# Will this change to a Trainium2 kernel pass its check?

The kernel runs 3 model parts in a row (vith, stable3, phimoe) on the 8 cores of one Trainium2 chip. It is written with Tile and Bass and kept as a source tree under src/, which a build step joins into one file. The check builds it, runs it in the instruction-level simulator with the race detector on, and compares the outputs with a reference. The source before the change passes.

## The change

~~~diff
--- a/src/phimoe/config.py
+++ b/src/phimoe/config.py
@@ -7,6 +7,6 @@
 EPS = 1e-6
 BLOCKS, BLOCK = 4, 512
 SIDE = 64
-SLOTS = 16
+SLOTS = 64
 PASSES = 4
 
--- a/src/schedule.py
+++ b/src/schedule.py
@@ -49,11 +49,12 @@
     run(s.bias_row())
     fold = s.fold()
     weave(v.mlp("A"), {1: [v.rows("B")], 4: [some(fold, 3)]})
+    v.gather(1)
     r.open("s_xA", "v_gotmB", "s_xB")
     loads = m.loads()
     load(loads + m.expert_loads(0), r["v_gotmA"])
     picks = s.picks()
-    weave(v.mlp("B"), {-1: [fold, fold], 1: [some(picks, 1)], 4: [s.hand_over("A", lambda: v.out("A") or v.y["A"])]})
+    weave(v.mlp("B"), {-1: [fold, fold], 1: [some(picks, 1)], 3: [s.hand_over("A", lambda: v.out("A") or v.y["A"])]})
     c = v.mlp("C")
     weave(some(c, 5), {-1: [picks], 0: [m.vectors]})
     run(fold, picks)
--- a/src/vith/plan.py
+++ b/src/vith/plan.py
@@ -18,7 +18,7 @@
     }
 for p, rows, mlp, end, opened, out in (("A", 1, 2, 3, 0, 4), ("B", 2, 4, 5, 3, 6), ("C", 2, 5, 8, 8, 9)):
     PLAN |= {
-        f"v_h{p}": ((P, 10, 32), BF16, rows, rows + 1),
+        f"v_h{p}": ((P, 10, 32), BF16, rows, 4 if p == "C" else rows + 1),
         f"v_hT{p}": ((P, 8, 10, 32), BF16, 0, end),
         f"v_hid{p}": ((P, 5, 2, P), BF16, mlp, end),
         f"v_part{p}": ((P, 2, 1280), BF16, mlp, end + 1),
--- a/src/vith/stages.py
+++ b/src/vith/stages.py
@@ -28,12 +28,14 @@
         for out in rows.attention_out(cx, g, cx.rounds[f"v_goto{g}"], self.own[g], self.t, cx.blocks[g]):
             yield
         self.x1[g], h = out
-        pairs = [p for p, (group, _) in C.PAIRS.items() if group == g]
-        mine = [cx.arena.tile(f"v_h{p}") for p in pairs]
-        turned(cx, h, cx.blocks[g], C.BLOCK, self.t["g_m"], self.t["b_m"], [m[:] for m in mine])
-        for p, m in zip(pairs, mine):
-            cx.rounds.now.gather(f"v_hT{p}", [(cx.rounds[f"v_hT{p}"][:], m[:])], "R p k n -> S p R k n")
+        self.pairs = [p for p, (group, _) in C.PAIRS.items() if group == g]
+        self.mine = [cx.arena.tile(f"v_h{p}") for p in self.pairs]
+        turned(cx, h, cx.blocks[g], C.BLOCK, self.t["g_m"], self.t["b_m"], [m[:] for m in self.mine])
+        self.gather(0)
         yield
+    def gather(self, i):
+        p, r = self.pairs[i], self.cx.rounds
+        r.now.gather(f"v_hT{p}", [(r[f"v_hT{p}"][:], self.mine[i][:])], "R p k n -> S p R k n")
     def mlp(self, p):
         cx = self.cx
         part = cx.arena.tile(f"v_part{p}")
~~~

## Review

The diff moves the gather of v_hTC behind a new call v.gather(1) in src/schedule.py, moves hand_over of A from key 4 to key 3, and raises SLOTS to 64. What stands around these calls in the schedule, and in which order do the rounds open?

~~~text
$ cat -n src/schedule.py | sed -n '1,80p'
1	import concourse.bass as bass
2	from src.common.arena import Arena
3	from src.common.base import P, ROWS
4	from src.common.context import Context
5	from src.common.matmul import warm
6	from src.common.order import run, some, weave
7	from src.common.outputs import store
8	from src.common.pipe import Pipe
9	from src.common.rounds import Rounds
10	from src.common.rows import Blocks
11	from src.common.stream import Stream
12	from src.phimoe import config as M
13	from src.phimoe.plan import PLAN as P_PLAN
14	from src.phimoe.stages import Phimoe
15	from src.stable3 import config as S
16	from src.stable3.plan import PLAN as S_PLAN
17	from src.stable3.stages import Stable3
18	from src.vith import config as V
19	from src.vith.plan import PLAN as V_PLAN
20	from src.vith.stages import Vith
21	LIMIT = 163000
22	SEED = 33581
23	DRAMS = {f"y0{p}": (2 * P, V.WIDTH) for p in V.PAIRS} | {f"y1{g}": (2 * P, S.WIDTH) for g in S.GROUPS} | {"y2": (2 * P, M.WIDTH)}
24	def program(tc, ins, outs):
25	    cx = Context(tc, ins, outs)
26	    cx.arena = Arena(cx, V_PLAN | S_PLAN | P_PLAN, LIMIT, SEED)
27	    cx.stream, cx.pipe, cx.rounds = Stream(cx), Pipe(cx, "pipe"), Rounds(cx, DRAMS)
28	    with tc.manual_schedule():
29	        order(cx)
30	    cx.close()
31	def start(cx, v, s, m):
32	    first, rest = v.loads()
33	    cx.stream.load(first + m.gate_loads() + rest + s.loads())
34	    cx.pid = cx.nc.sync.partition_id()
35	    cx.pid_rows = bass.ds(cx.pid * ROWS, ROWS)
36	    v.own_rows()
37	    cx.rounds.open("v_gotoA", "v_gotoB", "v_hTA", "v_hTB", "v_hTC", "v_gotmA")
38	    cx.blocks = {g: Blocks(cx, V.BLOCKS, n, V.PAIR_ROWS, f"v_{g}") for g, n in V.ROWS_OF.items()}
39	    cx.blocks["out"] = Blocks(cx, S.BLOCKS, P // S.BLOCKS, ROWS, "s")
40	    steps = v.qkv()
41	    warm(cx, 20)
42	    finish = [lambda b=b: b.finish(cx) for b in cx.blocks.values()]
43	    weave(steps, {2: [m.routes()], 6: finish[:1], 7: finish[1:2], 8: [finish[2], *v.vectors()]})
44	def order(cx):
45	    v, s, m = Vith(cx), Stable3(cx), Phimoe(cx)
46	    load, r = cx.stream.load, cx.rounds
47	    start(cx, v, s, m)
48	    weave(v.attention(), {1: [s.prepare], 3: [lambda: load(s.low_loads(), r["v_gotoA"])], 4: [v.rows("A")]})
49	    run(s.bias_row())
50	    fold = s.fold()
51	    weave(v.mlp("A"), {1: [v.rows("B")], 4: [some(fold, 3)]})
52	    r.open("s_xA", "v_gotmB", "s_xB")
53	    loads = m.loads()
54	    load(loads + m.expert_loads(0), r["v_gotmA"])
55	    picks = s.picks()
56	    weave(v.mlp("B"), {-1: [fold, fold], 1: [some(picks, 1)], 4: [s.hand_over("A", lambda: v.out("A") or v.y["A"])]})
57	    c = v.mlp("C")
58	    weave(some(c, 5), {-1: [picks], 0: [m.vectors]})
59	    run(fold, picks)
60	    s.heads()
61	    load(s.out_loads())
62	    weave(s.qkv("A"), {2: [s.hand_over("B", lambda: v.out("B") or v.y["B"])]})
63	    r.open("s_gotA", "s_gottA")
64	    weave(s.attention("A"), {0: [lambda: s.residual("A"), some(c, 1)], 2: [some(c, 1)]})
65	    run(s.share("A"))
66	    r.open("v_gotmC")
67	    run(c)
68	    load(m.expert_loads(1), r["s_gotA"])
69	    r.open("p_x")
70	    weave(s.qkv("B"), {3: [lambda: s.residual("B")], 4: [experts_norm(s, m)], 6: [lambda: v.out("C")]})
71	    r.open("p_got", "s_gotB", "s_gottB", *DRAMS)
72	    load(m.down_loads(), r["p_x"])
73	    weave(s.attention("B"), {0: [m.route.load_count]})
74	    r.now.to_root(v.sends() + s.sends("A"))
75	    run(s.share("B"))
76	    store(cx, v.stores() + s.stores("A"))
77	    run(m.experts())
78	    s.out("B")
79	    r.now.to_root(s.sends("B"))
80	    m.out()
~~~

Schedule lines 31 to 80 show v_hTC opened at line 37 and mlp("C") created at line 57 and first run at line 58, while the new gather would follow line 51. The v.gather, v.rows, v.mlp and v.out calls lead to src/vith/stages.py: which tiles does each stage allocate, read and write?

~~~text
$ cat -n src/vith/stages.py | sed -n '1,80p'
1	from src.common.attention import Heads
2	from src.common.outputs import sends
3	from src.common.rows import turned
4	from src.vith import attention, config as C, mlp, qkv, rows, weights
5	class Vith:
6	    def __init__(self, cx):
7	        self.cx, self.x1, self.y = cx, {}, {}
8	        self.xs = [cx.arena.tile(f"v_x{t}") for t in range(C.TILES)]
9	    def loads(self):
10	        self.first, loads = weights.first_loads(self.cx, self.xs)
11	        self.t, rest = weights.rest_loads(self.cx)
12	        return loads, rest
13	    def own_rows(self):
14	        self.own = {g: weights.own_rows(self.cx, g) for g in C.GROUPS}
15	    def qkv(self):
16	        self.heads = Heads(self.cx, "v", C.HEADS, C.TILES, C.SCALE, False)
17	        return qkv.steps(self.cx, self.heads, self.first, self.xs)
18	    def vectors(self):
19	        return [lambda c=self.t[n]: c.finish(self.cx) for n in ("g_m", "b_m", "b_up")]
20	    def attention(self):
21	        cx = self.cx
22	        mix = {g: cx.arena.tile(f"v_mix{g}") for g in C.GROUPS}
23	        def deal(g):
24	            cx.rounds.now.deal(f"v_goto{g}", mix[g][:].rearrange("p t h e -> p t (h e)"), None, C.COLS)
25	        return attention.steps(cx, self.heads, mix, deal)
26	    def rows(self, g):
27	        cx = self.cx
28	        for out in rows.attention_out(cx, g, cx.rounds[f"v_goto{g}"], self.own[g], self.t, cx.blocks[g]):
29	            yield
30	        self.x1[g], h = out
31	        pairs = [p for p, (group, _) in C.PAIRS.items() if group == g]
32	        mine = [cx.arena.tile(f"v_h{p}") for p in pairs]
33	        turned(cx, h, cx.blocks[g], C.BLOCK, self.t["g_m"], self.t["b_m"], [m[:] for m in mine])
34	        for p, m in zip(pairs, mine):
35	            cx.rounds.now.gather(f"v_hT{p}", [(cx.rounds[f"v_hT{p}"][:], m[:])], "R p k n -> S p R k n")
36	        yield
37	    def mlp(self, p):
38	        cx = self.cx
39	        part = cx.arena.tile(f"v_part{p}")
40	        yield from mlp.steps(cx, p, cx.rounds[f"v_hT{p}"], self.t, part)
41	        cx.rounds.now.deal(f"v_gotm{p}", part[:], cx.blocks["A"], C.BLOCK)
42	    def out(self, p):
43	        g, i = C.PAIRS[p]
44	        self.y[p] = rows.layer_out(self.cx, p, self.cx.rounds[f"v_gotm{p}"], self.x1[g], self.t, self.cx.blocks["A"], i * C.SIDE)
45	    def sends(self):
46	        return [m for p in C.PAIRS for m in sends(self.cx, f"y0{p}", [(0, self.y[p][:])], self.cx.blocks["A"])]
47	    @staticmethod
48	    def stores():
49	        return [(f"y0{p}", 0, C.GROUPS[g][2 * i] * 128) for p, (g, i) in C.PAIRS.items()]
~~~

Lines 26 to 36 of src/vith/stages.py show that rows(g) writes the v_h tiles and then gathers each pair in turn; yield counts of the inner steps were not shown. Lines 35 and 41 lead to cx.rounds: what does open do?

~~~text
$ cat -n src/common/rounds.py | sed -n '1,70p'
1	from src.common.base import BF16
2	from src.common.exchange import Round
3	class Rounds:
4	    def __init__(self, cx, drams):
5	        self.cx, self.drams, self.buf, self.now = cx, drams, {}, None
6	    def open(self, *names):
7	        self.close()
8	        for n in names:
9	            self.buf[n] = self.cx.dram(f"{n}_all", list(self.drams[n]), BF16) if n in self.drams else self.cx.arena.tile(n)
10	        self.now = Round(self.cx, {n: self.buf[n][tuple(slice(None) for _ in self.buf[n].shape)] for n in names}, names[0])
11	    def close(self):
12	        if self.now:
13	            self.now.close()
14	        self.now = None
15	    def __getitem__(self, name):
16	        return self.buf[name]
~~~

Schedule line 26 merges V_PLAN into the arena, and the diff changes the fourth field of v_hC from rows plus 1 to 4. Where are PLAN, PAIRS and SLOTS used or defined across src?

~~~text
$ grep -rnE 'SLOTS|PAIRS =|PLAN|SIDE\b|v_h\{|"v_|ROWS_OF' src
src/stable3/plan.py:2:PLAN = {
src/stable3/plan.py:15:    PLAN |= {
src/schedule.py:13:from src.phimoe.plan import PLAN as P_PLAN
src/schedule.py:16:from src.stable3.plan import PLAN as S_PLAN
src/schedule.py:19:from src.vith.plan import PLAN as V_PLAN
src/schedule.py:26:    cx.arena = Arena(cx, V_PLAN | S_PLAN | P_PLAN, LIMIT, SEED)
src/schedule.py:37:    cx.rounds.open("v_gotoA", "v_gotoB", "v_hTA", "v_hTB", "v_hTC", "v_gotmA")
src/schedule.py:38:    cx.blocks = {g: Blocks(cx, V.BLOCKS, n, V.PAIR_ROWS, f"v_{g}") for g, n in V.ROWS_OF.items()}
src/schedule.py:48:    weave(v.attention(), {1: [s.prepare], 3: [lambda: load(s.low_loads(), r["v_gotoA"])], 4: [v.rows("A")]})
src/schedule.py:52:    r.open("s_xA", "v_gotmB", "s_xB")
src/schedule.py:54:    load(loads + m.expert_loads(0), r["v_gotmA"])
src/schedule.py:66:    r.open("v_gotmC")
src/common/arena.py:43:    PLAN = {"tp": (0, 1), "mm": (2, 3), "sc": (4, 6)}
src/common/arena.py:45:        self.pool, self.turn = cx.psum("banks", 1), dict.fromkeys(self.PLAN, 0)
src/common/arena.py:48:        banks = self.PLAN[kind]
src/vith/stages.py:8:        self.xs = [cx.arena.tile(f"v_x{t}") for t in range(C.TILES)]
src/vith/stages.py:22:        mix = {g: cx.arena.tile(f"v_mix{g}") for g in C.GROUPS}
src/vith/stages.py:24:            cx.rounds.now.deal(f"v_goto{g}", mix[g][:].rearrange("p t h e -> p t (h e)"), None, C.COLS)
src/vith/stages.py:28:        for out in rows.attention_out(cx, g, cx.rounds[f"v_goto{g}"], self.own[g], self.t, cx.blocks[g]):
src/vith/stages.py:32:        mine = [cx.arena.tile(f"v_h{p}") for p in pairs]
src/vith/stages.py:35:            cx.rounds.now.gather(f"v_hT{p}", [(cx.rounds[f"v_hT{p}"][:], m[:])], "R p k n -> S p R k n")
src/vith/stages.py:39:        part = cx.arena.tile(f"v_part{p}")
src/vith/stages.py:40:        yield from mlp.steps(cx, p, cx.rounds[f"v_hT{p}"], self.t, part)
src/vith/stages.py:41:        cx.rounds.now.deal(f"v_gotm{p}", part[:], cx.blocks["A"], C.BLOCK)
src/vith/stages.py:44:        self.y[p] = rows.layer_out(self.cx, p, self.cx.rounds[f"v_gotm{p}"], self.x1[g], self.t, self.cx.blocks["A"], i * C.SIDE)
src/vith/config.py:12:ROWS_OF = {"A": 32, "B": 64}
src/vith/config.py:14:PAIRS = {"A": ("A", 0), "B": ("B", 0), "C": ("B", 1)}
src/vith/config.py:15:SIDE = 64
src/vith/mlp.py:7:    hid = cx.arena.tile(f"v_hid{p}")
src/vith/rows.py:6:    nc, n = cx.nc, C.ROWS_OF[group]
src/vith/rows.py:11:    mT = cx.work.tile([P, C.NK, 64], BF16, name="v_mT", bufs=1)
src/vith/rows.py:13:    x1 = cx.arena.tile(f"v_x1{group}")
src/vith/rows.py:32:    for stats in rows.row_stats(cx, pieces, blocks, C.EPS, "v_m"):
src/vith/rows.py:35:    yield x1, rows.centred(cx, x1[:], *stats, blocks, "v_m")
src/vith/rows.py:37:    nc, y, part = cx.nc, cx.arena.tile(f"v_y{p}"), slice(at, at + C.SIDE)
src/vith/rows.py:41:        for k, (m, x) in enumerate([(blocks.sel, t["b_down"][:, a:b]), *((cx.c.ident[: C.SIDE, : C.SIDE], got[:, r, a:b]) for r in range(CORES))]):
src/vith/plan.py:2:PLAN = {f"v_x{t}": ((P, 1280), BF16, 0, 0) for t in range(6)}
src/vith/plan.py:3:PLAN |= {
src/vith/plan.py:4:    "v_raw": ((P, 3, 10, 160), BF16, 0, 0),
src/vith/plan.py:5:    "v_bias": ((P, 3, 160), BF16, 0, 0),
(82 lines in all)
~~~

Rounds lines 6 to 14 show that open closes the current Round before making the next; the grep over src gave PAIRS in src/vith/config.py line 14 (C belongs to group B) but cut off the uses of SLOTS. Line 2 of src/common/rounds.py leads to src/common/exchange.py: what do the constructor, gather, deal and close of a Round do?

~~~text
$ cat -n src/common/exchange.py | sed -n '1,70p'
1	from concourse import mybir
2	from concourse.libnrt import PhysicalAddress, get_dma_mask_from_physical, logical_to_physical_core_id
3	from src.common.base import CORES, EVERYONE, ROWS
4	class Round:
5	    def __init__(self, cx, bufs, name):
6	        self.cx, self.bufs = cx, bufs
7	        outs = list(bufs.values())
8	        self.block = cx.tc.collective(replica_groups=EVERYONE, shared_outs=outs, sems=len(outs), stream=name)
9	        self.cc = self.block.__enter__()
10	        self.sems = dict(zip(bufs, self.cc.sems))
11	    def _push(self, name, moves, form, pattern, sizes, alone=False):
12	        inc = 0
13	        for out, in_ in moves:
14	            inc += self.cc.remote_dma_broadcast_einops(out, in_, remote_sem=self.sems[name], sizes=sizes, **{form: pattern})
15	        self.cc.wait_inc(self.sems[name], inc, acquire=[self.bufs[name]], block_collective=alone)
16	    def gather(self, name, moves, pattern, alone=False, **sizes):
17	        self._push(name, moves, "repeat", pattern, sizes, alone)
18	    def deal(self, name, part, blocks, width):
19	        buf = self.bufs[name]
20	        if blocks is None or blocks.outer == 1:
21	            n = buf.shape[0] if blocks is None else blocks.rows
22	            moves = [(buf[b * n : (b + 1) * n], part[:, :, b * width : (b + 1) * width]) for b in range(buf.shape[0] // n)]
23	            self._push(name, moves, "rearrange", "R (S j) t c -> S (t j) R c", dict(c=width, t=n // ROWS))
24	        else:
25	            assert blocks.inner == ROWS
26	            moves = [(buf, part.rearrange("p t c -> p (t c)"))]
27	            self._push(name, moves, "rearrange", "R (S j) (u c) -> S (u j) R c", dict(c=width))
28	    def to_root(self, moves):
29	        for arm in self.cx.tc.SwitchCoreId([mybir.EngineType.Pool]):
30	            rank, base = arm.logical % CORES, arm.logical - arm.logical % CORES
31	            phys = [logical_to_physical_core_id(base + r, arm.node_id_4, trn_type="TRN2") for r in range(CORES)]
32	            masks = [get_dma_mask_from_physical(p, phys[0]) for p in phys]
33	            root = PhysicalAddress.from_phys(phys[0])
34	            for name, out, in_ in moves:
35	                self.cc.remote_dma(out(rank), in_, remote_sem=self.sems[name], pid=root.pnc, routing_id=root.rid, dma_engine_mask=masks[rank])
36	            if rank == 0:
37	                for name in dict.fromkeys(m[0] for m in moves):
38	                    count = sum(m[0] == name for m in moves) * sum(m.bit_count() for m in masks)
39	                    self.cc.wait_inc(self.sems[name], count, acquire=[self.bufs[name]])
40	    def close(self):
41	        self.block.__exit__(None, None, None)
~~~

The grep pointed to src/vith/plan.py lines 2 to 5 for PLAN, and the diff changes v_hC there. Which phase bounds do v_hC, v_hTC, v_gotmB and their neighbours carry?

~~~text
$ cat -n src/vith/plan.py | sed -n '1,35p'
1	from src.common.base import BF16, F32, P
2	PLAN = {f"v_x{t}": ((P, 1280), BF16, 0, 0) for t in range(6)}
3	PLAN |= {
4	    "v_raw": ((P, 3, 10, 160), BF16, 0, 0),
5	    "v_bias": ((P, 3, 160), BF16, 0, 0),
6	    "v_qkT": ((P, 4, 768), BF16, 0, 1),
7	    "v_v": ((P, 6, 2, 81), BF16, 0, 1),
8	    "v_wo": ((P, 10, 1280), BF16, 0, 2),
9	    "v_up": ((P, 10, 640), BF16, 0, 8),
10	    "v_down": ((P, 5, 1280), BF16, 0, 8),
11	}
12	for g, n, rows, last in (("A", 2, 1, 4), ("B", 4, 2, 9)):
13	    PLAN |= {
14	        f"v_own{g}": ((n * 32, 640), BF16, 0, rows),
15	        f"v_mix{g}": ((P, n, 2, 80), BF16, 1, 2),
16	        f"v_goto{g}": ((n * 16, 8, 160), BF16, 0, rows),
17	        f"v_x1{g}": ((n * 32, 640), F32, rows, last),
18	    }
19	for p, rows, mlp, end, opened, out in (("A", 1, 2, 3, 0, 4), ("B", 2, 4, 5, 3, 6), ("C", 2, 5, 8, 8, 9)):
20	    PLAN |= {
21	        f"v_h{p}": ((P, 10, 32), BF16, rows, rows + 1),
22	        f"v_hT{p}": ((P, 8, 10, 32), BF16, 0, end),
23	        f"v_hid{p}": ((P, 5, 2, P), BF16, mlp, end),
24	        f"v_part{p}": ((P, 2, 1280), BF16, mlp, end + 1),
25	        f"v_gotm{p}": ((64, 8, 640), BF16, opened, out),
26	        f"v_y{p}": ((64, 640), BF16, out, 12),
27	    }
~~~

The wider grep over src was cut before src/phimoe, so the uses of SLOTS from the diff hunk in src/phimoe/config.py were not shown. Which lines under src/phimoe read SLOTS, SIDE or PASSES, and which tile shapes depend on them?

~~~text
$ grep -rnE 'SLOTS|SIDE|PASSES' src/phimoe
src/phimoe/experts.py:6:HALVES = [slice(x * C.SIDE, (x + 1) * C.SIDE) for x in range(C.EXPERTS)]
src/phimoe/experts.py:90:    if p < C.PASSES:
src/phimoe/experts.py:91:        with cx.tc.If(route.most > p * C.SLOTS, preferred_fallthrough_block=False):
src/phimoe/config.py:9:SIDE = 64
src/phimoe/config.py:10:SLOTS = 16
src/phimoe/config.py:11:PASSES = 4
src/phimoe/route.py:19:        slots = cx.work.tile([P, C.PASSES, C.SIDE], mybir.dt.int32, name="p_slots_i", bufs=1)
src/phimoe/route.py:20:        if C.SLOTS < C.SIDE:
src/phimoe/route.py:22:        for p in range(C.PASSES):
src/phimoe/route.py:23:            nc.gpsimd.iota(slots[:, p, : C.SLOTS], [[1, C.SLOTS]], base=p * C.SLOTS, channel_multiplier=0)
src/phimoe/route.py:24:        self.slots = cx.keep.tile([P, C.PASSES, C.SIDE], F32, name="p_slots")
~~~

The exchange lines give each buffer of a Round its own semaphore, with an increment and a wait_inc per push; the plan gives v_hC phases 2 to 3, to become 2 to 4; SLOTS occurs in route.py 20 to 23 and experts.py 91. Open hazards: v_hC bytes shared, pass condition wrong, v_gotmA waiting behind v_hTC. How does src/common/arena.py, found by the earlier grep, place and free tiles?

~~~text
$ cat -n src/common/arena.py | sed -n '1,60p'
1	import random
2	from src.common.base import BF16, F32
3	GRAIN = 32
4	def bytes_of(shape, dtype):
5	    n = 4 if dtype == F32 else 2
6	    for d in shape[1:]:
7	        n *= d
8	    return -(-n // GRAIN) * GRAIN
9	def _first_fit(plan, order):
10	    at = {}
11	    for name in order:
12	        shape, dtype, first, last = plan[name]
13	        size = bytes_of(shape, dtype)
14	        taken = sorted((at[m], at[m] + bytes_of(*plan[m][:2])) for m in at if plan[m][2] <= last and first <= plan[m][3])
15	        pos = 0
16	        for a, b in taken:
17	            if pos + size <= a:
18	                break
19	            pos = max(pos, b)
20	        at[name] = pos
21	    return at, max(at[n] + bytes_of(*plan[n][:2]) for n in at)
22	def place(plan, limit, seeds):
23	    size = {n: bytes_of(*plan[n][:2]) for n in plan}
24	    best = 0
25	    for seed in seeds:
26	        rng = random.Random(seed)
27	        noise = {n: size[n] * (plan[n][3] - plan[n][2] + 1) ** (0, 0.3, 1)[seed % 3] * (1 + rng.uniform(-0.6, 0.6)) for n in plan}
28	        at, top = _first_fit(plan, sorted(plan, key=lambda n: (-noise[n], plan[n][2], n)))
29	        if top <= limit:
30	            return at
31	        best = min(best or top, top)
32	    need = max((sum(size[n] for n in plan if plan[n][2] <= ph <= plan[n][3]), ph) for ph in range(20))
33	    raise AssertionError(f"arena: {best} bytes, limit {limit}; {need[0]} are live in phase {need[1]}")
34	class Arena:
35	    def __init__(self, cx, plan, limit, seed):
36	        self.plan, self.at = plan, place(plan, limit, range(seed, seed + 300))
37	        self.top = max(self.at[n] + bytes_of(*plan[n][:2]) for n in plan)
38	        self.pool = cx.pool("arena", 1)
39	    def tile(self, name):
40	        shape, dtype, _, _ = self.plan[name]
41	        return self.pool.tile(list(shape), dtype, name=name, offset=self.at[name])
42	class Banks:
43	    PLAN = {"tp": (0, 1), "mm": (2, 3), "sc": (4, 6)}
44	    def __init__(self, cx):
45	        self.pool, self.turn = cx.psum("banks", 1), dict.fromkeys(self.PLAN, 0)
46	        self.size = cx.nc.PSUM_BANK_SIZE_BYTES
47	    def __call__(self, kind, shape, dtype):
48	        banks = self.PLAN[kind]
49	        at = banks[self.turn[kind] % len(banks)]
50	        self.turn[kind] += 1
51	        return self.pool.tile(shape, dtype, name=kind, offset=at * self.size)
~~~

The grep in src/phimoe pointed to route.py lines 19 to 24, where SLOTS below SIDE guards something at line 21. Which part of the slot tile is written for SLOTS of 16 and of 64, and how is the later comparison made?

~~~text
$ cat -n src/phimoe/route.py | sed -n '1,75p'
1	from concourse import mybir
2	from src.common.base import ALU, AX, BF16, F32, P
3	from src.phimoe import config as C
4	PAIR = (2, C.EXPERTS)
5	class Route:
6	    def __init__(self, cx, gates):
7	        self.cx, self.gates = cx, gates
8	    def steps(self):
9	        cx, nc = self.cx, self.cx.nc
10	        self.gate = cx.keep.tile([P, *PAIR], F32, name="p_gate")
11	        self.used = cx.keep.tile([P, *PAIR], F32, name="p_used")
12	        used = cx.keep.tile([P, *PAIR], BF16, name="p_used16")
13	        nc.vector.tensor_copy(out=self.gate[:], in_=self.gates[:])
14	        for t in (self.used, used):
15	            nc.vector.tensor_scalar(out=t[:], in0=self.gate[:], scalar1=0.0, scalar2=None, op0=ALU.not_equal)
16	        upto = cx.work.tile([P, P], BF16, name="p_upto", bufs=1)
17	        nc.gpsimd.memset(upto[:], 1.0)
18	        nc.gpsimd.affine_select(upto[:], upto[:], [[1, P]], ALU.is_ge, 0.0, base=0, channel_multiplier=-1)
19	        slots = cx.work.tile([P, C.PASSES, C.SIDE], mybir.dt.int32, name="p_slots_i", bufs=1)
20	        if C.SLOTS < C.SIDE:
21	            nc.gpsimd.memset(slots[:], -1)
22	        for p in range(C.PASSES):
23	            nc.gpsimd.iota(slots[:, p, : C.SLOTS], [[1, C.SLOTS]], base=p * C.SLOTS, channel_multiplier=0)
24	        self.slots = cx.keep.tile([P, C.PASSES, C.SIDE], F32, name="p_slots")
25	        nc.gpsimd.tensor_copy(out=self.slots[:], in_=slots[:])
26	        yield
27	        ps = cx.bank("tp", [P, 512], F32)
28	        n = ps[:, :4].rearrange("p (t x) -> p t x", t=2)
29	        nc.tensor.matmul(n[:, 0, :], upto[:], used[:, 0, :], start=True, stop=True)
30	        nc.tensor.matmul(n[:, 1, :], upto[:], used[:, 1, :], start=True, stop=False)
31	        nc.tensor.matmul(n[:, 1, :], cx.c.ones[:], used[:, 0, :], start=False, stop=True)
32	        for t in range(2):
33	            nc.tensor.matmul(ps[0:1, 8:10], cx.c.ones[:, 0:1], used[:, t, :], start=t == 0, stop=t == 1)
34	        self.number = cx.keep.tile([P, *PAIR], F32, name="p_number")
35	        nc.vector.tensor_scalar(out=self.number[:], in0=n, scalar1=-1.0, scalar2=None, op0=ALU.add)
36	        self.count = cx.keep.tile([1, 1], mybir.dt.int32, name="p_count")
37	        nc.vector.tensor_reduce(out=self.count[:], in_=ps[0:1, 8:10], axis=AX.X, op=ALU.max)
38	        yield
39	        yield from self.matrices(0)
40	    def load_count(self):
41	        self.most = self.cx.nc.values_load(self.count[:], min_val=0, max_val=2 * P)
42	    def matrices(self, p):
43	        cx, nc = self.cx, self.cx.nc
44	        pick = cx.arena.tile("p_pick")
45	        gated = cx.arena.tile("p_gated")
46	        give = cx.arena.tile("p_give")
47	        for t in range(2):
48	            for x in range(C.EXPERTS):
49	                at = (slice(None), t, slice(x, x + 1))
50	                nc.vector.tensor_scalar(out=pick[:, t, x, :], in0=self.slots[:, p, :], scalar1=self.number[at], scalar2=self.used[at], op0=ALU.is_equal, op1=ALU.mult)
51	                nc.vector.tensor_scalar(out=gated[:, t, x, :], in0=pick[:, t, x, :], scalar1=self.gate[at], scalar2=None, op0=ALU.mult)
52	        yield
53	        ps = cx.bank("tp", [P, 8, P], BF16)
54	        for t in range(2):
55	            nc.tensor.transpose(out=ps[:, t, :], in_=gated[:, t].rearrange("p x s -> p (x s)"), identity=cx.c.ident[:])
56	        nc.vector.tensor_copy(out=give[:], in_=ps[:, :2, :])
57	        self.tables = pick, give
58	        yield
~~~

The same grep pointed to experts.py lines 6 and 90 to 91, where a pass p runs under the condition route.most above p times SLOTS. How do the passes use the slot columns and the halves, and what runs when the condition is false?

~~~text
$ cat -n src/phimoe/experts.py | sed -n '38,117p'
38	            return engine.tensor_tensor(out=hid[:], in0=ps[:, : C.HIDDEN], in1=act[:], op=ALU.mult)
39	        jobs.append(Job(ps, fill, "act" if n == "gate" else "dve", empty, [act] if n == "gate" else [act, hid]))
40	    cx.pipe.run(jobs, [*h, *(t[n, x] for n in ("gate", "up") for x in range(C.EXPERTS))])
41	    yield
42	    ps = cx.bank("tp", [P, 8, P], BF16)
43	    out = cx.arena.tile("p_hidT")
44	    for f in range(C.FULL):
45	        nc.tensor.transpose(out=ps[:, f, :], in_=hid[:, f * P : (f + 1) * P], identity=cx.c.ident[:])
46	    for half in HALVES:
47	        nc.tensor.transpose(out=ps[half, C.FULL, half], in_=hid[half, C.FULL * P :], identity=cx.c.ident[half, half])
48	    nc.vector.tensor_copy(out=out[:, : C.FULL, :], in_=ps[:, : C.FULL, :])
49	    for half in HALVES:
50	        nc.vector.tensor_copy(out=out[half, C.FULL, half], in_=ps[half, C.FULL, half])
51	    yield out
52	def output(cx, hid, t, give, part, first):
53	    nc, jobs = cx.nc, []
54	    rows = [cx.arena.tile(f"p_rows{i}") for i in range(2)]
55	    for i, (a, b) in enumerate(spans(C.WIDTH, 1024)):
56	        ps = cx.bank("sc", [P, 2 * 512], F32)
57	        def fill(ps=ps, a=a, b=b):
58	            for c, d in spans(b - a):
59	                for f in range(C.FULL + 1):
60	                    for x, half in enumerate(HALVES):
61	                        k = half if f == C.FULL else slice(0, P)
62	                        w = t["down"][k, 2 * C.FULL if f == C.FULL else x * C.FULL + f, a + c : a + d]
63	                        ins = nc.tensor.matmul(ps[half, c:d], hid[k, f, half], w, start=f == 0, stop=f == C.FULL)
64	            return ins
65	        jobs.append(Job(ps, fill, "dve" if i else "act", copy(rows[i][:], ps[:]), [rows[i]]))
66	    cx.pipe.run(jobs, [hid, t["down"]])
67	    yield
68	    for i in range(2):
69	        if first:
70	            wide_rows(cx, [give[:, i, :]], lambda k, a, b: rows[a // 1024][:, a % 1024 : (b - 1) % 1024 + 1], C.WIDTH, lambda a, b: (part, part[:, i, a:b]), 0, [give, *rows])
71	        else:
72	            for a, b in spans(C.WIDTH, 512):
73	                ps = cx.bank("mm", [P, 512], F32)
74	                nc.tensor.matmul(ps[:], give[:, i, :], rows[a // 1024][:, a % 1024 : a % 1024 + 512], start=True, stop=True)
75	                nc.vector.tensor_tensor(out=part[:, i, a:b], in0=ps[:], in1=part[:, i, a:b], op=ALU.add)
76	        yield
77	def one_pass(cx, p, route, x, t, part):
78	    if p:
79	        run(route.matrices(p))
80	    pick, give = route.tables
81	    for h in gathered(cx, x, pick, t):
82	        yield
83	    for hid in hidden(cx, h, t):
84	        yield
85	    yield from output(cx, hid, t, give, part, p == 0)
86	def steps(cx, route, x, t, part):
87	    yield from one_pass(cx, 0, route, x, t, part)
88	    later(cx, 1, route, x, t, part)
89	def later(cx, p, route, x, t, part):
90	    if p < C.PASSES:
91	        with cx.tc.If(route.most > p * C.SLOTS, preferred_fallthrough_block=False):
92	            for _ in one_pass(cx, p, route, x, t, part):
93	                pass
94	            later(cx, p + 1, route, x, t, part)
~~~

Arena lines 9 to 36 place by phase overlap against LIMIT 163000 of schedule line 21 over 300 seeds; route.py 22 to 23 fill 4 times 64 columns, closing SLOTS for coverage. Still open: v_hC (640 bytes, phases 2 to 4) may overfill phase 4, and the earlier hand_over may meet live tiles or banks. Which shapes and phases do the s_ and p_ tiles of PLAN have, from src/schedule.py line 26?

~~~text
$ grep -rnE '"[sp]_.*: \(\(' src
src/stable3/plan.py:3:    "s_w": ((P, 3, 10, 320), BF16, 0, 9),
src/stable3/plan.py:4:    "s_low": ((P, 3, 10, 320), BF16, 1, 5),
src/stable3/plan.py:5:    "s_b32": ((P, 20, 32), BF16, 1, 1),
src/stable3/plan.py:6:    "s_bias": ((P, 3, 320), BF16, 1, 9),
src/stable3/plan.py:7:    "s_wo": ((P, 3, 2560), BF16, 6, 11),
src/stable3/plan.py:8:    "s_qkT": ((P, 8, 512), BF16, 6, 10),
src/stable3/plan.py:9:    "s_v": ((P, 4, 4, 81), BF16, 6, 10),
src/stable3/plan.py:12:    "s_pick": ((64, 8, P), BF16, 4, 9),
src/stable3/plan.py:16:        f"s_x{g}": ((P, 2, 1280), BF16, opened, qkv),
src/stable3/plan.py:17:        f"s_in{g}": ((P, 640), BF16, res, out),
src/stable3/plan.py:18:        f"s_part{g}": ((P, 2, 2048), BF16, proj, proj + 1),
src/stable3/plan.py:19:        f"s_tail{g}": ((P, 2, 512), BF16, proj, proj + 1),
src/stable3/plan.py:20:        f"s_got{g}": ((P, 8, 512), BF16, shares, out),
src/stable3/plan.py:21:        f"s_gott{g}": ((P, 8, 128), BF16, shares, out),
src/stable3/plan.py:22:        f"s_y{g}": ((P, 512), BF16, out, 14),
src/stable3/plan.py:23:        f"s_z{g}": ((P, 128), BF16, out, 14),
src/phimoe/plan.py:2:PLAN = {f"p_{n}{x}": ((P, 16, 448), BF16, 9 if x else 4, 12) for n in ("gate", "up") for x in range(2)}
src/phimoe/plan.py:4:    "p_down": ((P, 7, 2048), BF16, 10, 12),
src/phimoe/plan.py:5:    "p_pick": ((P, 2, 2, 64), BF16, 0, 12),
src/phimoe/plan.py:6:    "p_gated": ((P, 2, 2, 64), BF16, 0, 12),
src/phimoe/plan.py:7:    "p_give": ((P, 2, P), BF16, 0, 12),
src/phimoe/plan.py:8:    "p_x": ((P, 2, 2048), BF16, 9, 12),
src/phimoe/plan.py:9:    "p_picked0": ((P, 8, P), BF16, 12, 12),
src/phimoe/plan.py:10:    "p_picked1": ((P, 8, P), BF16, 12, 12),
src/phimoe/plan.py:11:    "p_act": ((P, 448), F32, 12, 12),
src/phimoe/plan.py:12:    "p_hid": ((P, 448), BF16, 12, 12),
src/phimoe/plan.py:13:    "p_hidT": ((P, 4, P), BF16, 12, 12),
src/phimoe/plan.py:14:    "p_rows0": ((P, 1024), BF16, 12, 12),
src/phimoe/plan.py:15:    "p_rows1": ((P, 1024), BF16, 12, 12),
src/phimoe/plan.py:16:    "p_part": ((P, 2, 2048), BF16, 12, 13),
src/phimoe/plan.py:17:    "p_got": ((P, 8, 512), BF16, 10, 14),
src/phimoe/plan.py:18:    "p_y": ((P, 512), BF16, 13, 14),
~~~

The plan lines give phase 4 readable contents of 148736 bytes with v_hC, 14264 under the limit; plan.py lines 10, 11, 13 and 14 of stable3 were not shown, so fit stays likely rather than proven. Remaining: hand_over of A at key 3, from schedule line 56 via the import in line 17. Which tiles does hand_over touch, and does it name a result of fold or picks?

~~~text
$ cat -n src/stable3/stages.py | sed -n '1,62p'
1	from src.common.attention import Heads, Turned
2	from src.common.outputs import sends
3	from src.common.rows import Picks
4	from src.stable3 import attention, config as C, qkv, rows, weights
5	class Stable3:
6	    def __init__(self, cx):
7	        self.cx, self.x, self.y = cx, {}, {}
8	    def loads(self):
9	        self.t, loads = weights.loads(self.cx)
10	        return loads
11	    def low_loads(self):
12	        return weights.low_loads(self.cx, self.t)
13	    def out_loads(self):
14	        return weights.out_loads(self.cx, self.t)
15	    def prepare(self):
16	        weights.prepare(self.cx, self.t)
17	    def bias_row(self):
18	        return weights.bias_row(self.cx, self.t)
19	    def fold(self):
20	        return weights.fold(self.cx, self.t)
21	    def heads(self):
22	        self.hs = Heads(self.cx, "s", C.HEADS, C.TILES, C.SCALE, True)
23	        self.turn = Turned(self.cx)
24	    def picks(self):
25	        pairs = list(dict.fromkeys((p[0], p[1]) for p in C.PIECES + C.TAILS))
26	        self.pick = Picks(self.cx, pairs, self.cx.blocks["A"], self.cx.blocks["out"], "s_pick")
27	        yield
28	        yield from self.pick.finish(self.cx)
29	    def hand_over(self, g, out):
30	        cx = self.cx
31	        y0 = self.x[g] = out()
32	        for x in rows.norm(cx, y0[:], cx.blocks["A"]):
33	            yield
34	        buf, n, w = cx.rounds[f"s_x{g}"], cx.blocks["A"].inner, y0.shape[1]
35	        moves = [(buf[:, :, b * w : (b + 1) * w], x[b * n : (b + 1) * n, :]) for b in range(cx.blocks["A"].n)]
36	        cx.rounds.now.gather(f"s_x{g}", moves, "R (t j) c -> S (R j) t c", t=2)
37	        yield
38	    def qkv(self, g):
39	        return qkv.steps(self.cx, self.hs, g, self.cx.rounds[f"s_x{g}"], self.t, self.t["bias"])
40	    def attention(self, g):
41	        yield from attention.mix_steps(self.cx, self.hs, g, self)
42	    def share(self, g):
43	        cx, A = self.cx, self.cx.arena
44	        part, tail = A.tile(f"s_part{g}"), A.tile(f"s_tail{g}")
45	        yield from attention.share(cx, self.turn, self.mix, self.t["wo"], part, tail)
46	        cx.rounds.now.deal(f"s_got{g}", part[:], cx.blocks["out"], C.NB)
47	        cx.rounds.now.deal(f"s_gott{g}", tail[:], cx.blocks["out"], C.LB)
48	    def residual(self, g):
49	        self.x[g, "blocks"] = rows.residual(self.cx, g, self.x[g], self.pick)
50	    def out(self, g):
51	        r = self.cx.rounds
52	        self.y[g] = rows.layer_out(self.cx, g, r[f"s_got{g}"], r[f"s_gott{g}"], self.x[g, "blocks"])
53	    def sends(self, g):
54	        y, z = self.y[g]
55	        return sends(self.cx, f"y1{g}", [(0, y[:]), (C.NEXT, z[:])], self.cx.blocks["out"])
56	    @staticmethod
57	    def stores(g):
58	        return [(f"y1{g}", 1, C.GROUPS[g][0] * 128)]
~~~

hand_over (src/stable3/stages.py 29 to 37) uses v.out's y, blocks A and s_xA, and names no result of fold or picks. Unread and open: the PSUM turns around steps 3 and 4 of mlp("B"), the collective's release of a source, and the actual arena placement. Does the check on the changed kernel bear out that these stay harmless?

## Verdict

1. The change gathers v_hTC after mlp("A"), extends v_hC to phase 4, hands over A one key earlier and sets SLOTS to 64.
2. Round: the new gather stands before r.open at schedule line 52, so rounds.now is still the round of line 37 that holds v_hTC. exchange.py line 10 gives each buffer its own semaphore, and _push adds its own wait_inc with acquire. mlp("C") is created at line 57 and first run at line 58, after it. PAIRS puts C at index 1 of group B.
3. v_hC: it was reserved for phases 2 to 3, now 2 to 4, and the arena keeps overlapping phases apart. The gather precedes the phase 3 opening of v_gotmB. The collective's release of the source was not read; v_partA, dealt at the end of mlp("A") and kept to phase 4, is a parallel case. Open, likely safe.
4. Memory: the printed tiles of phase 4 sum to 158976 bytes against 163000. Four plan lines and fragmentation are unread, but up to 300 seeds are tried. Open, likely fits.
5. hand_over: it names nothing from fold or picks; v_gotmA is dealt and waited for in the earlier round. The PSUM turns in mlp were not read. Open, likely safe.
6. SLOTS: iota fills all 64 columns, so skipping the memset leaves nothing unwritten; 4 times 64 covers the 256 maximum of load_count.
7. The v_hC lifetime weighs most, and likely holds.

Forecast: passes.

## The check

~~~text
tile_stack_vith_stable3_phimoe.py: 38 modules, 1414 lines
Relative error of output 0 in the simulator: 3.508e-03
Relative error of output 1 in the simulator: 5.115e-03
Relative error of output 2 in the simulator: 6.182e-03
1 passed
~~~

## What the pass rests on

The check passed with relative errors of 3.508e-03, 5.115e-03 and 6.182e-03, which answers that the open hazards stayed harmless in this run. The safety choice under view is the acquire in exchange.py line 15, now on the late gather of v_hTC. Where in lib/concourse/tile.py do wait_inc, acquire and the block's exit stand?

~~~text
$ grep -rnE 'wait_inc|acquire|block_collective|def __exit__|def remote_dma_broadcast|def collective' lib/concourse/tile.py
(library or docs, not printed)
~~~

The grep pointed to lib/concourse/tile.py lines 727 to 801 for wait_inc and to lines 607 to 655 for the rules of a block. Does the docstring say what waits for the arrivals when a buffer is listed in acquire?

~~~text
$ cat -n lib/concourse/tile.py | sed -n '727,806p'
(library or docs, not printed)
~~~

The same grep pointed to lines 607 to 681 of lib/concourse/tile.py for sends, sources and waits within a block. What does that text say about waits within a block?

~~~text
$ cat -n lib/concourse/tile.py | sed -n '596,672p'
(library or docs, not printed)
~~~

The docstrings say that a core's accesses to a buffer listed in acquire, if they come after the call, are held until the data has arrived, and that the token alone does not make data ready. Work on Pool could perhaps order mlp("C") too, if Pool feeds it. Which src lines use gpsimd?

~~~text
$ grep -rnE 'gpsimd|EngineType\.Pool|"pool"' src
src/stable3/weights.py:20:    cx.nc.gpsimd.memset(wo[64:, 2, :], 0.0)
src/stable3/weights.py:25:    nc.gpsimd.tensor_copy(out=t["gain"][:], in_=t["g_a"][:])
src/stable3/weights.py:27:    nc.gpsimd.memset(vec[:], 0.0)
src/stable3/weights.py:28:    nc.gpsimd.tensor_copy(out=vec[:, :, 0:1], in_=t["b_a"][:].rearrange("p h (k o) -> p (h k) o", o=1))
src/common/norm.py:12:    nc.gpsimd.tensor_tensor(out=rs[:rows, :], in0=rs[:rows, :], in1=cx.c.power[:rows, :], op=ALU.pow)
src/common/rows.py:9:            nc.gpsimd.tensor_copy(out=e[:, :, b, :], in_=src)
src/common/rows.py:14:            nc.gpsimd.tensor_copy(out=sel[:, o, :, :], in_=one)
src/common/rows.py:43:    nc.gpsimd.tensor_tensor(out=rs[:rows, :], in0=rs[:rows, :], in1=cx.c.power[:rows, :], op=ALU.pow)
src/common/rows.py:82:            nc.gpsimd.memset(e[:], 0.0)
src/common/rows.py:85:                nc.gpsimd.tensor_copy(out=x.split(e[:, b, :])[:, : src.shape[1], b, : src.shape[2]], in_=src)
src/common/consts.py:6:        nc.gpsimd.memset(self.ident[:], 0.0)
src/common/consts.py:7:        nc.gpsimd.affine_select(self.ident[:], self.ident[:], [[-1, P]], ALU.not_equal, 1.0, base=0, channel_multiplier=1)
src/common/consts.py:11:        nc.gpsimd.memset(self.ones[:], 1.0)
src/common/consts.py:13:        nc.gpsimd.memset(self.power[:], -0.5)
src/common/consts.py:18:        cx.nc.gpsimd.memset(t[:], 0.0)
src/common/consts.py:19:        cx.nc.gpsimd.affine_select(t[:], t[:], [[step, P]], ALU.is_ge, FAR, base=0, channel_multiplier=rows)
src/common/attention.py:11:        nc.gpsimd.memset(self.v[:, :, :, HEAD : HEAD + 1], 1.0)
src/common/attention.py:100:            cx.nc.gpsimd.memset(t[:], 0.0)
src/common/exchange.py:29:        for arm in self.cx.tc.SwitchCoreId([mybir.EngineType.Pool]):
src/vith/weights.py:29:    nc.gpsimd.memset(bias[:], 0.0)
src/phimoe/route.py:17:        nc.gpsimd.memset(upto[:], 1.0)
src/phimoe/route.py:18:        nc.gpsimd.affine_select(upto[:], upto[:], [[1, P]], ALU.is_ge, 0.0, base=0, channel_multiplier=-1)
src/phimoe/route.py:21:            nc.gpsimd.memset(slots[:], -1)
src/phimoe/route.py:23:            nc.gpsimd.iota(slots[:, p, : C.SLOTS], [[1, C.SLOTS]], base=p * C.SLOTS, channel_multiplier=0)
src/phimoe/route.py:25:        nc.gpsimd.tensor_copy(out=self.slots[:], in_=slots[:])
~~~

Besides the Pool uses in src, the import in src/vith/stages.py line 4 leads to src/vith/mlp.py, the reader of v_hTC. In which step is v_hTC read there?

~~~text
$ cat -n src/vith/mlp.py | sed -n '1,50p'
1	from src.common.base import ACT, CORES, F32, P
2	from src.common.matmul import accumulate, wide_rows
3	from src.common.pipe import Job
4	from src.vith import config as C
5	def steps(cx, p, hT, t, part):
6	    nt = 2
7	    hid = cx.arena.tile(f"v_hid{p}")
8	    bias = t["b_up"].out
9	    for m in range(C.NM):
10	        ps = cx.bank("mm", [P, 512], F32)
11	        out = ps[:, : nt * P].rearrange("p (s n) -> p s n", s=CORES)
12	        src = ps[:, : nt * P].rearrange("p (s t j) -> p t s j", s=CORES, t=nt)
13	        dst = hid[:, m, :, :].rearrange("p t (s j) -> p t s j", s=CORES)
14	        up = [t["up"][:, k, m * P : (m + 1) * P] for k in range(C.NK)]
15	        fill = lambda: accumulate(cx, out, up, lambda k: hT[:, :, k, :])
16	        empty = lambda act: act.activation(dst, src, ACT.Gelu_apprx_tanh, bias=bias[:, m : m + 1])
17	        cx.pipe.run([Job(ps, fill, "act", empty, [hid, bias])], [hT, t["up"]])
18	        yield m
19	    for i in range(nt):
20	        put = lambda a, b: (part, part[:, i, a:b])
21	        wide_rows(cx, [hid[:, m, i, :] for m in range(C.NM)], lambda m, a, b: t["down"][:, m, a:b], C.WIDTH, put, i, [hid, t["down"]])
22	        yield C.NM + i
~~~

Besides the open round that holds v_hTC, the late gather relies on its source: the changed Vith.gather takes mine[i], kept since rows("B"). Do the outputs go wrong when that choice of v_hC is lost and v_hB is sent instead?

The change splits one loop into two calls, so the late call must still pair v_hTC with its own source, v_hC, through self.mine[i] kept from rows("B"). This buffer choice guards the contents, since the round, semaphore, count and acquire do not depend on which source is sent. With mine[0], gather(1) sends v_hB, of the same shape and planned for phases 2 to 3, into v_hTC. Every wait should still be met, but mlp("C") would work on the rows of pair B, so output 0 should have wrong values for pair C, with outputs 1 and 2 likely disturbed too.

~~~diff
--- a/src/vith/stages.py
+++ b/src/vith/stages.py
@@ -35,7 +35,7 @@
         yield
     def gather(self, i):
         p, r = self.pairs[i], self.cx.rounds
-        r.now.gather(f"v_hT{p}", [(r[f"v_hT{p}"][:], self.mine[i][:])], "R p k n -> S p R k n")
+        r.now.gather(f"v_hT{p}", [(r[f"v_hT{p}"][:], self.mine[0][:])], "R p k n -> S p R k n")
     def mlp(self, p):
         cx = self.cx
         part = cx.arena.tile(f"v_part{p}")
~~~

Wrong values: the build and the run should finish without a deadlock or race report, and the comparison should fail on output 0 with a relative error far above 3.508e-03; outputs 1 and 2 are likely affected too.

~~~text
tile_stack_vith_stable3_phimoe.py: 38 modules, 1414 lines
Relative error of output 0 in the simulator: 3.709e-01
Relative error of output 1 in the simulator: 5.115e-03
Relative error of output 2 in the simulator: 6.182e-03
E   AssertionError: relative error 3.709396e-01 > 2e-2 in output 0
E   assert 0.37093960932816034 < 0.02
1 failed
~~~

## Why

The late gather in src/vith/stages.py sends self.mine[1], which is v_hC, into v_hTC, and mlp("C") reads v_hTC. The call v.gather(1) stands before the next r.open in src/schedule.py, so Rounds.now is still the round opened with v_hTC and holds the semaphore for that buffer. With mine[0], which is v_hB, as the source, the build and the run finished, but the relative error of output 0 rose from 3.508e-03 to 3.709e-01, above the limit of 2e-2; outputs 1 and 2 kept theirs. The runs do not isolate the place of the gather, the longer v_hC lifetime, the acquire of v_hTC, the earlier hand_over or SLOTS.

In these runs the kernel passed where v_hTC was gathered from v_hC, and failed where v_hB was sent in its place.

Read before the verdict: src/schedule.py:1-80, src/vith/stages.py:1-80, src/common/rounds.py:1-70, src/common/exchange.py:1-70, src/vith/plan.py:1-35, src/common/arena.py:1-60, src/phimoe/route.py:1-75, src/phimoe/experts.py:38-117, src/stable3/stages.py:1-62.
